# Will this change to a Trainium2 kernel pass its check?

The kernel runs 3 model parts in a row (gptneo, yuan, nllbd) on the 8 cores of one Trainium2 chip. It is written with Tile and Bass and kept as a source tree under src/, which a build step joins into one file. The check builds it, runs it in the instruction-level simulator with the race detector on, and compares the outputs with a reference. The source before the change passes.

## The change

~~~diff
--- a/src/common/exchange.py
+++ b/src/common/exchange.py
@@ -3,8 +3,10 @@
 LANDING = ["g_got", "y0", "y_mix", "y1", "n_got", "n_mixes", "n_parts", "y2"]
 def opened(core, slots):
     return core.tc.collective(replica_groups=[list(range(8))], sems=len(slots), shared_outs=[core.mem[n] for n in LANDING])
-def gather(core, out, own, arrived, sent, pattern):
-    core.cc.remote_dma_broadcast_einops(out, own, remote_sem=core.slot[arrived], local_sem=core.slot[sent], repeat=pattern)
-def scatter(core, out, parts, arrived, sent, pattern, sizes):
-    core.cc.remote_dma_broadcast_einops(out, parts, remote_sem=core.slot[arrived], local_sem=core.slot[sent], rearrange=pattern, sizes=sizes)
+def gather(core, out, own, arrived, sent):
+    slot = core.slot
+    core.cc.remote_dma_broadcast_einops(out, own, remote_sem=slot[arrived], local_sem=slot[sent], repeat="R p f -> S p R f")
+def scatter(core, out, parts, arrived, sent):
+    slot = core.slot
+    core.cc.remote_dma_broadcast_einops(out, parts, remote_sem=slot[arrived], local_sem=slot[sent], rearrange="R p S f -> S p R f")
 
--- /dev/null
+++ b/src/common/products.py
@@ -0,0 +1,10 @@
+def chain(core, acc, pairs, start=True, stop=True):
+    n = len(pairs)
+    for i, (a, b) in enumerate(pairs):
+        x = core.nc.tensor.matmul(acc, a, b, start=start and i == 0, stop=stop and i == n - 1)
+    return x
+def row(core, acc, bias, stop=False):
+    return core.nc.tensor.matmul(acc, core.mem["ones"][0:1, :], bias, start=True, stop=stop)
+def add(core, acc, terms, start=False, stop=False):
+    return chain(core, acc, [(core.mem["ident"], t) for t in terms], start, stop)
+
--- /dev/null
+++ b/src/common/softmax.py
@@ -0,0 +1,10 @@
+from src.common.types import ACT, ALU
+def exponentials(core, out, scores, shift, scale, total):
+    return core.nc.scalar.activation(out, scores, ACT.Exp, bias=shift, scale=scale, accum_out=total)
+def shares(core, parts, total, inverse, sem, at):
+    dve, s = core.nc.vector, core.sem[sem]
+    dve.reciprocal(inverse, total).then_inc(s, 1)
+    dve.wait_ge(s, at + 1)
+    for out, values in parts:
+        dve.tensor_scalar(out, values, inverse, None, ALU.mult).then_inc(s, 1)
+
--- /dev/null
+++ b/src/gptneo/config.py
@@ -0,0 +1,6 @@
+WIDTH = 2048
+HIDDEN = 8192 // 8
+EPS = 1e-5
+BLOCKS = WIDTH // 128
+UNITS = HIDDEN // 128
+
--- a/src/gptneo/norm.py
+++ b/src/gptneo/norm.py
@@ -2,12 +2,13 @@
 from src.common.norm import row_stats
 from src.common.types import ALU
 from src.common.vectors import ROWS, first
+from src.gptneo.config import EPS, WIDTH
 def run(core):
     nc, mem, sem = core.nc, core.mem, core.sem
     pe, act, dve = nc.tensor, nc.scalar, nc.vector
     small, xn = mem["small"], mem["g_xn"]
     dve.wait_ge(sem["g_in"], 16)
-    row_stats(core, mem["g_x"], 2048, 1e-5, small[:, 0:24], small[:, 24:26], small[:, 26:28], "g_norm", 0)
+    row_stats(core, mem["g_x"], WIDTH, EPS, small[:, 0:24], small[:, 24:26], small[:, 26:28], "g_norm", 0)
     dve.wait_ge(sem["g_norm"], 4)
     dve.tensor_scalar(xn, mem["g_x"], small[:, 24:25], small[:, 27:28], ALU.subtract, ALU.mult).then_inc(sem["g_xn"], 1)
     vectors.turn(core)
--- a/src/gptneo/reduce.py
+++ b/src/gptneo/reduce.py
@@ -1,24 +1,22 @@
+from src.common import products
+from src.common.exchange import ARRIVED, gather, scatter
 from src.common.vectors import WIDTHS, first
-from src.common.exchange import ARRIVED, gather, scatter
 def send_parts(core):
     sem, pool = core.sem, core.nc.gpsimd
     pool.wait_ge(sem["g_pa"], 2)
     pool.wait_ge(sem["g_pv"], 2)
-    scatter(core, core.mem["g_got"], core.mem["g_part"], "g_parts", "sent", "R p S f -> S p R f", None)
+    scatter(core, core.mem["g_got"], core.mem["g_part"], "g_parts", "sent")
 def run(core):
     nc, mem, sem = core.nc, core.mem, core.sem
     pe, dve, pool = nc.tensor, nc.vector, nc.gpsimd
-    acc, y0_own, y0 = mem["g_y0"], mem["y0_own"], mem["y0"]
+    acc, at = mem["g_y0"], first(WIDTHS, "gptneo_b_down")
     pe.wait_ge(sem["g_own"], 1)
-    at = first(WIDTHS, "gptneo_b_down")
-    pe.matmul(acc, mem["ident"], mem["x_own"], start=True, stop=False)
-    pe.matmul(acc, mem["ones"][0:1, :], mem["brow"][0:1, at : at + 256], start=False, stop=False)
+    products.row(core, acc, mem["brow"][0:1, at : at + 256])
+    products.add(core, acc, [mem["x_own"]])
     pe.wait_ge(sem["g_parts"], ARRIVED)
-    for r in range(8):
-        i = pe.matmul(acc, mem["ident"], mem["g_got"][:, r], start=False, stop=r == 7)
-    i.then_inc(sem["g_y0p"], 1)
+    products.add(core, acc, [mem["g_got"][:, r] for r in range(8)], stop=True).then_inc(sem["g_y0p"], 1)
     dve.wait_ge(sem["g_y0p"], 1)
-    dve.tensor_copy(y0_own, acc).then_inc(sem["g_y0"], 1)
+    dve.tensor_copy(mem["y0_own"], acc).then_inc(sem["g_y0"], 1)
     pool.wait_ge(sem["g_y0"], 1)
-    gather(core, y0, y0_own, "g_y0_all", "sent", "R p f -> S p R f")
+    gather(core, mem["y0"], mem["y0_own"], "g_y0_all", "sent")
 
--- a/src/nllbd/attend.py
+++ b/src/nllbd/attend.py
@@ -1,22 +1,7 @@
-from src.common.types import ACT, ALU, FREE
 from src.common.exchange import gather
-BLOCKS = (1, 3)
-FLIPPED = (2, 1)
-def queries(core, i):
-    nc, mem, sem = core.nc, core.mem, core.sem
-    pe, act, dve = nc.tensor, nc.scalar, nc.vector
-    if i == 0:
-        pe.wait_ge(sem["mask"], 2)
-        for h in range(2):
-            pe.matmul(mem[f"n_sc{h}"][:, :128], mem["ident"], mem["mask"], start=True, stop=False)
-    pe.wait_ge(sem["n_post"], (2, 6)[i])
-    for b, bank in ((0, "n_qp"), (1, "n_kp"))[: FLIPPED[i]]:
-        pe.transpose(mem[bank], mem["n_out"][:, 128 * b : 128 * b + 128], mem["ident"]).then_inc(sem["n_flip"], 1)
-    act.wait_ge(sem["n_flip"], 2 * i + 1)
-    act.activation(mem["n_qT"], mem["n_qp"], ACT.Copy, scale=0.125).then_inc(sem["n_flipe"], 1)
-    if i == 0:
-        dve.wait_ge(sem["n_flip"], 2)
-        dve.tensor_copy(mem["n_kT"], mem["n_kp"]).then_inc(sem["n_flipe"], 1)
+from src.common.softmax import exponentials, shares
+from src.common.types import FREE
+from src.nllbd.config import BLOCKS
 def run(core, i):
     nc, mem, sem = core.nc, core.mem, core.sem
     pe, act, dve, pool = nc.tensor, nc.scalar, nc.vector, nc.gpsimd
@@ -33,12 +18,11 @@
         dve.reduce_max(small[:, 32 + h : 33 + h], mem[f"n_sc{h}"][:, :n], FREE, negate=True).then_inc(sem["n_max"], 1)
     for h in range(2):
         act.wait_ge(sem["n_max"], 2 * i + h + 1)
-        act.activation(mem["n_p"][:, h, :n], mem[f"n_sc{h}"][:, :n], ACT.Exp, bias=small[:, 32 + h : 33 + h], accum_out=small[:, 34 + h : 35 + h]).then_inc(sem["n_exp"], 1)
+        exponentials(core, mem["n_p"][:, h, :n], mem[f"n_sc{h}"][:, :n], small[:, 32 + h : 33 + h], 1.0, small[:, 34 + h : 35 + h]).then_inc(sem["n_exp"], 1)
     for h in range(2):
         dve.wait_ge(sem["n_exp"], 2 * i + h + 1)
-        dve.reciprocal(small[:, 36 + h : 37 + h], small[:, 34 + h : 35 + h]).then_inc(sem["n_prob"], 1)
-        dve.wait_ge(sem["n_prob"], 4 * i + 2 * h + 1)
-        dve.tensor_scalar(mem["n_pb"][:, h, :n], mem["n_p"][:, h, :n], small[:, 36 + h : 37 + h], None, ALU.mult).then_inc(sem["n_prob"], 1)
+        part = (mem["n_pb"][:, h, :n], mem["n_p"][:, h, :n])
+        shares(core, [part], small[:, 34 + h : 35 + h], small[:, 36 + h : 37 + h], "n_prob", 4 * i + 2 * h)
         pe.wait_ge(sem["n_prob"], 4 * i + 2 * h + 2)
         for c in range(BLOCKS[i]):
             x = pe.transpose(mem[f"n_pt{h}"][:, c, :], mem["n_pb"][:, h, 128 * c : 128 * c + 128], mem["ident"])
@@ -59,5 +43,5 @@
         act.wait_ge(sem["sent"], 96)
     act.copy(mem["n_mix_own"], mem["n_mx"]).then_inc(sem["n_mixe"], 1)
     pool.wait_ge(sem["n_mixe"], i + 1)
-    gather(core, mem["n_mixes"], mem["n_mix_own"], ("n_mix_a", "n_mix_c")[i], "sent", "R p f -> S p R f")
+    gather(core, mem["n_mixes"], mem["n_mix_own"], ("n_mix_a", "n_mix_c")[i], "sent")
 
--- /dev/null
+++ b/src/nllbd/config.py
@@ -0,0 +1,12 @@
+EPS = 1e-5
+SCALE = 0.125
+SITES = ("a", "c", "m")
+WIDTH = {"a": 384, "c": 128, "m": 512}
+COL = {"a": 0, "c": 384, "m": 512}
+BIAS = {"a": "nllbd_b_q", "c": "nllbd_b_cq", "m": "nllbd_b_up"}
+PIECES = (((0, 256), (256, 384)), ((0, 128),), ((0, 256), (256, 512)))
+POSTS = (0, 4, 6, 10)
+US = (0, 2, 3)
+BLOCKS = (1, 3)
+BEFORE = (3, 5, 8)
+
--- a/src/nllbd/ffn.py
+++ b/src/nllbd/ffn.py
@@ -1,7 +1,6 @@
-from src.common.exchange import ARRIVED, gather, scatter
+from src.common.exchange import scatter
 from src.common.stream import RING, RING_NAMES
 from src.common.types import ACT, ALU
-from src.common.vectors import WIDTHS, first
 from src.nllbd.plan import W_DOWN
 def run(core):
     nc, mem, sem = core.nc, core.mem, core.sem
@@ -30,24 +29,5 @@
     dve.tensor_copy(part[:, 512:1024], mem["n_dn1"]).then_inc(sem["n_dnv"], 1)
     pool.wait_ge(sem["n_dna"], 1)
     pool.wait_ge(sem["n_dnv"], 1)
-    scatter(core, mem["n_parts"], mem["n_part"], "n_parts", "sent", "R p S f -> S p R f", None)
-def reduce(core):
-    nc, mem, sem = core.nc, core.mem, core.sem
-    pe, dve, pool = nc.tensor, nc.vector, nc.gpsimd
-    acc, at = mem["n_y"], first(WIDTHS, "nllbd_b_down")
-    pe.wait_ge(sem["n_xc"], 4)
-    pe.matmul(acc, mem["ones"][0:1, :], mem["brow"][0:1, at : at + 128], start=True, stop=False)
-    pe.matmul(acc, mem["ident"], mem["n_x_bf"], start=False, stop=False)
-    pe.wait_ge(sem["n_x"], 2)
-    pe.matmul(acc, mem["ident"], mem["n_x_lo"], start=False, stop=False)
-    pe.wait_ge(sem["n_parts"], ARRIVED)
-    for r in range(8):
-        x = pe.matmul(acc, mem["ident"], mem["n_parts"][:, r, :], start=False, stop=r == 7)
-    x.then_inc(sem["n_y2"], 1)
-    dve.wait_ge(sem["n_y2"], 1)
-    dve.tensor_copy(mem["n_y2_own"], acc).then_inc(sem["n_y2e"], 1)
-    pool.wait_ge(sem["n_y2e"], 1)
-    gather(core, mem["y2"], mem["n_y2_own"], "n_y2_all", "sent", "R p f -> S p R f")
-    dve.wait_ge(sem["n_y2_all"], ARRIVED)
-    pool.wait_ge(sem["sent"], 176)
+    scatter(core, mem["n_parts"], mem["n_part"], "n_parts", "sent")
 
--- a/src/nllbd/norm.py
+++ b/src/nllbd/norm.py
@@ -1,7 +1,7 @@
+from src.common import products
 from src.common.exchange import ARRIVED, gather
 from src.common.types import ACT, ALU, F32
-from src.nllbd.plan import COL, SITES, WIDTH
-BEFORE = (3, 5, 7)
+from src.nllbd.config import BEFORE, COL, EPS, PIECES, POSTS, SITES, US, WIDTH
 def send(core, i, x, x_bf):
     nc, mem, sem = core.nc, core.mem, core.sem
     pe, act, dve, pool = nc.tensor, nc.scalar, nc.vector, nc.gpsimd
@@ -17,10 +17,7 @@
     dve.bn_stats(pay.bitcast(F32)[:, 64:70], x).then_inc(sem["n_pay"], 1)
     pool.wait_ge(sem["n_paye"], i + 1)
     pool.wait_ge(sem["n_pay"], i + 1)
-    gather(core, mem["n_got"].bitcast(F32), pay.bitcast(F32), f"n_pay_{SITES[i]}", "sent", "R p f -> S p R f")
-PIECES = (((0, 256), (256, 384)), ((0, 128),), ((0, 256), (256, 512)))
-POSTS = (0, 4, 6, 10)
-US = (0, 2, 3)
+    gather(core, mem["n_got"].bitcast(F32), pay.bitcast(F32), f"n_pay_{SITES[i]}", "sent")
 def project(core, i):
     nc, mem, sem = core.nc, core.mem, core.sem
     pe, dve, pool = nc.tensor, nc.vector, nc.gpsimd
@@ -30,16 +27,14 @@
     dve.wait_ge(sem[f"n_pay_{site}"], ARRIVED)
     dve.bn_aggr(small[:, 16:18], got.bitcast(F32)[:, :, 64:70]).then_inc(sem["n_stat"], 1)
     dve.wait_ge(sem["n_stat"], 3 * i + 1)
-    dve.tensor_scalar(small[:, 18:19], small[:, 17:18], 1e-5, None, ALU.add).then_inc(sem["n_stat"], 1)
+    dve.tensor_scalar(small[:, 18:19], small[:, 17:18], EPS, None, ALU.add).then_inc(sem["n_stat"], 1)
     pool.wait_ge(sem["n_stat"], 3 * i + 2)
     pool.tensor_tensor(small[:, 19:20], small[:, 18:19], mem["half"], ALU.pow).then_inc(sem["n_stat"], 1)
     pe.wait_ge(sem[f"n_pay_{site}"], ARRIVED)
     dve.wait_ge(sem["n_rowe"], 2 * i + 2)
     for j, (a, b) in enumerate(PIECES[i]):
         at = POSTS[i] + 2 * j
-        for r in range(8):
-            x = pe.matmul(u[j][:, : b - a], got[:, r, 0:128], w[:, r, a:b], start=r == 0, stop=r == 7)
-        x.then_inc(sem["n_u"], 1)
+        products.chain(core, u[j][:, : b - a], [(got[:, r, 0:128], w[:, r, a:b]) for r in range(8)]).then_inc(sem["n_u"], 1)
         dve.wait_ge(sem["n_u"], US[i] + j + 1)
         dve.scalar_tensor_tensor(z[:, a:b], rows[:, 0, a:b], small[:, 16:17], u[j][:, : b - a], ALU.mult, ALU.subtract, reverse1=True).then_inc(sem["n_post"], 1)
         dve.wait_ge(sem["n_post"], at + 1)
--- a/src/nllbd/plan.py
+++ b/src/nllbd/plan.py
@@ -1,16 +1,13 @@
 from src.common.exchange import ARRIVED
+from src.nllbd.config import SITES
 from src.yuan.plan import NEXT, SOURCES
 SEMS = ["n_rows", "n_rowe", "n_mem", "n_meme", "n_pay", "n_payt", "n_paye", "n_payc", "n_stat", "n_u", "n_post"]
 SEMS += ["n_flip", "n_flipe", "n_sc", "n_max", "n_exp", "n_prob", "n_pt", "n_pte", "n_ptv", "n_mix", "n_mixe", "n_x", "n_xc", "n_xs"]
 SEMS += ["n_ht", "n_hida", "n_hidv", "n_dn", "n_dna", "n_dnv", "n_y2", "n_y2e"]
-SITES = ("a", "c", "m")
 SLOTS = [f"n_pay_{s}" for s in SITES] + ["n_mix_a", "n_mix_c", "n_parts", "n_y2_all"]
 MEM, W_CK, W_CV = (SOURCES + i for i in range(3))
 W_QKV, W_CQ = NEXT, NEXT + 4
 W_O, W_UP, W_CO, W_DOWN = (NEXT + i for i in (5, 6, 7, 8))
-WIDTH = {"a": 384, "c": 128, "m": 512}
-COL = {"a": 0, "c": 384, "m": 512}
-BIAS = {"a": "nllbd_b_q", "c": "nllbd_b_cq", "m": "nllbd_b_up"}
 def rows(core, n):
     return core.ins["nllbd_w_" + n][:, :].rearrange("(r p) n -> p r n", p=128)
 def sources(core):
--- a/src/nllbd/prepare.py
+++ b/src/nllbd/prepare.py
@@ -1,6 +1,7 @@
 from src.common.stream import RING, RING_NAMES
 from src.common.vectors import ROWS, WIDTHS, first
-from src.nllbd.plan import BIAS, COL, SITES, W_CQ, W_QKV, W_UP, WIDTH
+from src.nllbd.config import BIAS, COL, SITES, WIDTH
+from src.nllbd.plan import W_CQ, W_QKV, W_UP
 VECTORS = [(f"nllbd_g_{s}", f"nllbd_b_{s}") for s in SITES]
 def row(core, i, j):
     pe, act, mem, sem = core.nc.tensor, core.nc.scalar, core.mem, core.sem
--- /dev/null
+++ b/src/nllbd/queries.py
@@ -0,0 +1,19 @@
+from src.common.types import ACT
+from src.nllbd.config import SCALE
+FLIPPED = (2, 1)
+def run(core, i):
+    nc, mem, sem = core.nc, core.mem, core.sem
+    pe, act, dve = nc.tensor, nc.scalar, nc.vector
+    if i == 0:
+        pe.wait_ge(sem["mask"], 2)
+        for h in range(2):
+            pe.matmul(mem[f"n_sc{h}"][:, :128], mem["ident"], mem["mask"], start=True, stop=False)
+    pe.wait_ge(sem["n_post"], (2, 6)[i])
+    for b, bank in ((0, "n_qp"), (1, "n_kp"))[: FLIPPED[i]]:
+        pe.transpose(mem[bank], mem["n_out"][:, 128 * b : 128 * b + 128], mem["ident"]).then_inc(sem["n_flip"], 1)
+    act.wait_ge(sem["n_flip"], 2 * i + 1)
+    act.activation(mem["n_qT"], mem["n_qp"], ACT.Copy, scale=SCALE).then_inc(sem["n_flipe"], 1)
+    if i == 0:
+        dve.wait_ge(sem["n_flip"], 2)
+        dve.tensor_copy(mem["n_kT"], mem["n_kp"]).then_inc(sem["n_flipe"], 1)
+
--- /dev/null
+++ b/src/nllbd/reduce.py
@@ -0,0 +1,21 @@
+from src.common import products
+from src.common.exchange import ARRIVED, gather
+from src.common.vectors import WIDTHS, first
+def run(core):
+    nc, mem, sem = core.nc, core.mem, core.sem
+    pe, dve, pool = nc.tensor, nc.vector, nc.gpsimd
+    acc, at = mem["n_y"], first(WIDTHS, "nllbd_b_down")
+    pe.wait_ge(sem["n_xc"], 4)
+    products.row(core, acc, mem["brow"][0:1, at : at + 128])
+    products.add(core, acc, [mem["n_x_bf"]])
+    pe.wait_ge(sem["n_x"], 2)
+    products.add(core, acc, [mem["n_x_lo"]])
+    pe.wait_ge(sem["n_parts"], ARRIVED)
+    products.add(core, acc, [mem["n_parts"][:, r, :] for r in range(8)], stop=True).then_inc(sem["n_y2"], 1)
+    dve.wait_ge(sem["n_y2"], 1)
+    dve.tensor_copy(mem["n_y2_own"], acc).then_inc(sem["n_y2e"], 1)
+    pool.wait_ge(sem["n_y2e"], 1)
+    gather(core, mem["y2"], mem["n_y2_own"], "n_y2_all", "sent")
+    dve.wait_ge(sem["n_y2_all"], ARRIVED)
+    pool.wait_ge(sem["sent"], 176)
+
--- a/src/nllbd/residual.py
+++ b/src/nllbd/residual.py
@@ -1,3 +1,4 @@
+from src.common import products
 from src.common.exchange import ARRIVED
 from src.common.stream import RING, RING_NAMES
 from src.common.types import ALU
@@ -6,21 +7,15 @@
 def add(core, i):
     nc, mem, sem = core.nc, core.mem, core.sem
     pe, act, dve = nc.tensor, nc.scalar, nc.vector
-    acc, at = mem["n_y"], first(WIDTHS, ("nllbd_b_o", "nllbd_b_co")[i])
+    acc, load, at = mem["n_y"], (W_O, W_CO)[i], first(WIDTHS, ("nllbd_b_o", "nllbd_b_co")[i])
     pe.wait_ge(sem["n_xc"], 2 * i)
-    pe.matmul(acc, mem["ones"][0:1, :], mem["brow"][0:1, at : at + 128], start=True, stop=False)
-    if i == 0:
-        pe.matmul(acc, mem["ident"], mem["y1_own"][:, 0:128], start=False, stop=False)
-    else:
-        pe.wait_ge(sem["n_x"], 1)
-        pe.matmul(acc, mem["ident"], mem["n_x_bf"], start=False, stop=False)
-        pe.matmul(acc, mem["ident"], mem["n_x_lo"], start=False, stop=False)
-    load = (W_O, W_CO)[i]
+    products.row(core, acc, mem["brow"][0:1, at : at + 128])
+    pe.wait_ge(sem["n_x"], i)
+    products.add(core, acc, [mem["y1_own"][:, 0:128]] if i == 0 else [mem["n_x_bf"], mem["n_x_lo"]])
     pe.wait_ge(sem[RING_NAMES[load % RING]], 16 * (load // RING + 1))
     pe.wait_ge(sem[("n_mix_a", "n_mix_c")[i]], ARRIVED)
-    for r in range(8):
-        x = pe.matmul(acc, mem["n_mixes"][:, r, :], mem[("n_w_o", "n_w_co")[i]][:, r, :], start=False, stop=r == 7)
-    x.then_inc(sem["n_xs"], 1)
+    w = mem[("n_w_o", "n_w_co")[i]]
+    products.chain(core, acc, [(mem["n_mixes"][:, r, :], w[:, r, :]) for r in range(8)], start=False).then_inc(sem["n_xs"], 1)
     act.wait_ge(sem["n_xs"], i + 1)
     act.copy(mem["n_x_bf"], acc).then_inc(sem["n_xc"], 1)
     dve.wait_ge(sem["n_xc"], 2 * i + 1)
--- a/src/schedule.py
+++ b/src/schedule.py
@@ -1,9 +1,10 @@
 from src.common import consts, exchange, stream, vectors, warm
 from src.gptneo import down, norm, reduce, up
 from src.gptneo import plan as gptneo
-from src.nllbd import attend, ffn, prepare, residual, sources
+from src.nllbd import attend, ffn, prepare, queries, residual, sources
 from src.nllbd import norm as norms
 from src.nllbd import plan as nllbd
+from src.nllbd import reduce as total
 from src.yuan import keys, output, project, rotary, scores, softmax, values
 from src.yuan import plan as yuan
 SEMS = consts.NAMES + stream.RING_NAMES + vectors.NAMES + gptneo.SEMS + yuan.SEMS + nllbd.SEMS
@@ -60,7 +61,7 @@
     stream.issue(core, core.nc.scalar, nllbd.late(core, "a"), nllbd.W_O)
     prepare.row(core, 0, 1)
     norms.project(core, 0)
-    attend.queries(core, 0)
+    queries.run(core, 0)
     attend.run(core, 0)
     prepare.row(core, 1, 0)
     prepare.row(core, 1, 1)
@@ -71,7 +72,7 @@
     stream.issue(core, core.nc.scalar, nllbd.late(core, "c"), nllbd.W_CO)
     sources.values(core)
     norms.project(core, 1)
-    attend.queries(core, 1)
+    queries.run(core, 1)
     attend.run(core, 1)
     prepare.row(core, 2, 0)
     warm.run(core, 1, "warm", w)
@@ -84,5 +85,5 @@
     norms.project(core, 2)
     ffn.run(core)
     warm.run(core, 9, "n_rowp", w)
-    ffn.reduce(core)
+    total.run(core)
 
--- /dev/null
+++ b/src/yuan/config.py
@@ -0,0 +1,6 @@
+WIDTH = 2048
+BLOCKS = WIDTH // 128
+EPS = 1e-6
+SCALE = 0.088388348
+SETS, GROUPS, PAIRS = 2, 32, 4
+
--- a/src/yuan/output.py
+++ b/src/yuan/output.py
@@ -1,4 +1,5 @@
 import concourse.bass as bass
+from src.common import products
 from src.common.exchange import ARRIVED, gather
 from src.common.stream import RING, RING_NAMES
 from src.yuan.plan import W_O
@@ -17,14 +18,12 @@
     pe.wait_ge(sem["y_soft"], 16)
     pe.wait_ge(sem["n_ptv"], c)
     pe.wait_ge(sem["y_res"], 1)
-    pe.matmul(acc, mem["ident"], mem["y0_res"][:, c, :], start=True, stop=False)
+    products.add(core, acc, [mem["y0_res"][:, c, :]], start=True)
     pe.wait_ge(sem["y_mixes"], ARRIVED)
-    for k in range(16):
-        i = pe.matmul(acc, mix[:, k // 2, k % 2, :], w[:, k, :], start=False, stop=k == 15)
-    i.then_inc(sem["y_out"], 1)
+    products.chain(core, acc, [(mix[:, k // 2, k % 2, :], w[:, k, :]) for k in range(16)], start=False).then_inc(sem["y_out"], 1)
     dve.wait_ge(sem["y_out"], c + 1)
     dve.tensor_copy(mem["y1_own"][:, 128 * c : 128 * c + 128], acc).then_inc(sem["y_y1"], 1)
 def spread(core):
     core.nc.gpsimd.wait_ge(core.sem["y_y1"], 2)
-    gather(core, core.mem["y1"], core.mem["y1_own"], "y_y1_all", "sent", "R p f -> S p R f")
+    gather(core, core.mem["y1"], core.mem["y1_own"], "y_y1_all", "sent")
 
--- a/src/yuan/project.py
+++ b/src/yuan/project.py
@@ -1,8 +1,9 @@
-from src.common import flip
+from src.common import flip, products
 from src.common.exchange import ARRIVED
 from src.common.stream import RING, RING_NAMES
 from src.common.types import ACT, ALU
 from src.common.vectors import ROWS, first
+from src.yuan.config import BLOCKS, EPS, WIDTH
 from src.yuan.plan import W_QKV
 def run(core):
     nc, mem, sem = core.nc, core.mem, core.sem
@@ -13,7 +14,7 @@
     act.wait_ge(sem["g_y0_all"], ARRIVED)
     act.activation(mem["y_sq"], y0, ACT.Square, accum_out=small[:, 0:1]).then_inc(sem["y_norm"], 1)
     dve.wait_ge(sem["y_norm"], 1)
-    dve.tensor_scalar(small[:, 1:2], small[:, 0:1], 1.0 / 2048, 1e-6, ALU.mult, ALU.add).then_inc(sem["y_norm"], 1)
+    dve.tensor_scalar(small[:, 1:2], small[:, 0:1], 1.0 / WIDTH, EPS, ALU.mult, ALU.add).then_inc(sem["y_norm"], 1)
     pool.wait_ge(sem["y_norm"], 2)
     pool.tensor_tensor(small[:, 2:3], small[:, 1:2], mem["half"], ALU.pow).then_inc(sem["y_norm"], 1)
     for i in (W_QKV, W_QKV + 1):
@@ -22,12 +23,8 @@
     pe.wait_ge(sem["y_hTa"], 2)
     pe.wait_ge(sem["y_hTv"], 2)
     qk, v = mem["y_qk"].rearrange("p a b c -> p (a b c)"), mem["y_v"]
-    for k in range(16):
-        i = pe.matmul(qk, y0T[:, k, :], w[:, k, 0:2, :].rearrange("p a n -> p (a n)"), start=k == 0, stop=k == 15)
-    i.then_inc(sem["y_proj"], 1)
+    products.chain(core, qk, [(y0T[:, k, :], w[:, k, 0:2, :].rearrange("p a n -> p (a n)")) for k in range(BLOCKS)]).then_inc(sem["y_proj"], 1)
     i = W_QKV + 2
     pe.wait_ge(sem[RING_NAMES[i % RING]], 16 * (i // RING + 1))
-    for k in range(16):
-        i = pe.matmul(v, y0T[:, k, :], w[:, k, 2, :], start=k == 0, stop=k == 15)
-    i.then_inc(sem["y_proj"], 1)
+    products.chain(core, v, [(y0T[:, k, :], w[:, k, 2, :]) for k in range(BLOCKS)]).then_inc(sem["y_proj"], 1)
 
--- a/src/yuan/softmax.py
+++ b/src/yuan/softmax.py
@@ -1,5 +1,6 @@
-from src.common.types import ACT, ALU, FREE
-SCALE = 0.088388348
+from src.common.softmax import exponentials, shares
+from src.common.types import ALU, FREE
+from src.yuan.config import SCALE
 def run(core, s):
     nc, mem, sem = core.nc, core.mem, core.sem
     act, dve = nc.scalar, nc.vector
@@ -17,12 +18,9 @@
     dve.wait_ge(soft, at + 2)
     dve.tensor_scalar(small[:, 5:6], small[:, 4:5], -SCALE, None, ALU.mult).then_inc(soft, 1)
     act.wait_ge(soft, at + 3)
-    act.activation(p[:, 0:129], row[:, 0:129], ACT.Exp, bias=small[:, 5:6], scale=SCALE, accum_out=small[:, 6:7]).then_inc(sem["y_exp"], 1)
+    exponentials(core, p[:, 0:129], row[:, 0:129], small[:, 5:6], SCALE, small[:, 6:7]).then_inc(sem["y_exp"], 1)
     dve.wait_ge(sem["y_exp"], s + 1)
-    dve.reciprocal(small[:, 7:8], small[:, 6:7]).then_inc(soft, 1)
-    dve.wait_ge(soft, at + 4)
-    dve.tensor_scalar(pb, p[:, 0:128], small[:, 7:8], None, ALU.mult).then_inc(soft, 1)
-    dve.tensor_scalar(small[:, 8:9], p[:, 128:129], small[:, 7:8], None, ALU.mult).then_inc(soft, 1)
+    shares(core, [(pb, p[:, 0:128]), (small[:, 8:9], p[:, 128:129])], small[:, 6:7], small[:, 7:8], "y_soft", at + 3)
     dve.wait_ge(soft, at + 5)
     dve.transpose(pt.rearrange("p j g -> p (j g)"), pb).then_inc(soft, 1)
     dve.wait_ge(soft, at + 7)
--- a/src/yuan/values.py
+++ b/src/yuan/values.py
@@ -26,5 +26,5 @@
 def send(core):
     core.nc.gpsimd.wait_ge(core.sem["y_mix"], 2)
     own = core.mem["y_mix_own"].rearrange("p h b -> p (h b)")
-    gather(core, core.mem["y_mix"].rearrange("p r h b -> p r (h b)"), own, "y_mixes", "sent", "R p f -> S p R f")
+    gather(core, core.mem["y_mix"].rearrange("p r h b -> p r (h b)"), own, "y_mixes", "sent")
 
~~~

## Review

The diff moves constants into src/nllbd/config.py, and one value differs on the way: BEFORE was (3, 5, 7) in src/nllbd/norm.py and becomes (3, 5, 8). What does BEFORE gate in that file, on which engine and semaphore, and what follows the wait?

~~~text
$ cat -n src/nllbd/norm.py | sed -n '1,60p'
1	from src.common.exchange import ARRIVED, gather
2	from src.common.types import ACT, ALU, F32
3	from src.nllbd.plan import COL, SITES, WIDTH
4	BEFORE = (3, 5, 7)
5	def send(core, i, x, x_bf):
6	    nc, mem, sem = core.nc, core.mem, core.sem
7	    pe, act, dve, pool = nc.tensor, nc.scalar, nc.vector, nc.gpsimd
8	    pay = mem["n_pay"]
9	    for eng in (pe, dve):
10	        eng.wait_ge(*((sem["y_y1"], 1) if i == 0 else (sem["n_xc"], 2 * i - (eng is pe))))
11	    for eng in (act, dve):
12	        eng.wait_ge(sem["sent"], 16 * BEFORE[i])
13	    pe.transpose(mem["n_payp"], x_bf, mem["ident"]).then_inc(sem["n_payt"], 1)
14	    act.wait_ge(sem["gown"], 1)
15	    act.wait_ge(sem["n_payt"], i + 1)
16	    act.activation(pay[:, 0:128], mem["n_payp"], ACT.Copy, scale=mem["gown"][:, i : i + 1]).then_inc(sem["n_paye"], 1)
17	    dve.bn_stats(pay.bitcast(F32)[:, 64:70], x).then_inc(sem["n_pay"], 1)
18	    pool.wait_ge(sem["n_paye"], i + 1)
19	    pool.wait_ge(sem["n_pay"], i + 1)
20	    gather(core, mem["n_got"].bitcast(F32), pay.bitcast(F32), f"n_pay_{SITES[i]}", "sent", "R p f -> S p R f")
21	PIECES = (((0, 256), (256, 384)), ((0, 128),), ((0, 256), (256, 512)))
22	POSTS = (0, 4, 6, 10)
23	US = (0, 2, 3)
24	def project(core, i):
25	    nc, mem, sem = core.nc, core.mem, core.sem
26	    pe, dve, pool = nc.tensor, nc.vector, nc.gpsimd
27	    site = SITES[i]
28	    got, small, u, z = mem["n_got"], mem["small"], (mem["n_u0"], mem["n_u1"]), mem["n_z"]
29	    w, rows = mem[("n_w_qkv", "n_w_cq", "n_w_up")[i]], mem["n_rows"][:, :, COL[site] : COL[site] + WIDTH[site]]
30	    dve.wait_ge(sem[f"n_pay_{site}"], ARRIVED)
31	    dve.bn_aggr(small[:, 16:18], got.bitcast(F32)[:, :, 64:70]).then_inc(sem["n_stat"], 1)
32	    dve.wait_ge(sem["n_stat"], 3 * i + 1)
33	    dve.tensor_scalar(small[:, 18:19], small[:, 17:18], 1e-5, None, ALU.add).then_inc(sem["n_stat"], 1)
34	    pool.wait_ge(sem["n_stat"], 3 * i + 2)
35	    pool.tensor_tensor(small[:, 19:20], small[:, 18:19], mem["half"], ALU.pow).then_inc(sem["n_stat"], 1)
36	    pe.wait_ge(sem[f"n_pay_{site}"], ARRIVED)
37	    dve.wait_ge(sem["n_rowe"], 2 * i + 2)
38	    for j, (a, b) in enumerate(PIECES[i]):
39	        at = POSTS[i] + 2 * j
40	        for r in range(8):
41	            x = pe.matmul(u[j][:, : b - a], got[:, r, 0:128], w[:, r, a:b], start=r == 0, stop=r == 7)
42	        x.then_inc(sem["n_u"], 1)
43	        dve.wait_ge(sem["n_u"], US[i] + j + 1)
44	        dve.scalar_tensor_tensor(z[:, a:b], rows[:, 0, a:b], small[:, 16:17], u[j][:, : b - a], ALU.mult, ALU.subtract, reverse1=True).then_inc(sem["n_post"], 1)
45	        dve.wait_ge(sem["n_post"], at + 1)
46	        dve.wait_ge(sem["n_stat"], 3 * i + 3)
47	        dve.scalar_tensor_tensor(mem["n_out"][:, a:b], z[:, a:b], small[:, 19:20], rows[:, 1, a:b], ALU.mult, ALU.add).then_inc(sem["n_post"], 1)
~~~

BEFORE[i] times 16 is a wait on sem sent by the Activation and Vector engines before the payload tile n_pay is rewritten (lines 11 to 17). The third wait rises from 112 to 128. In what order does src/schedule.py, also in the diff, issue the sends, and are eight of them issued ahead of the third norms.send?

~~~text
$ cat -n src/schedule.py | sed -n '11,88p'
11	def run(core):
12	    gptneo.load_input(core)
13	    vectors.load(core)
14	    mem, sync = core.mem, core.nc.sync
15	    stream.issue(core, sync, gptneo.stream(core), gptneo.UP)
16	    stream.issue(core, sync, yuan.stream(core, sync.partition_id(), nllbd.sources(core), nllbd.projections(core)), gptneo.END)
17	    consts.build(core)
18	    pid = core.nc.gpsimd.partition_id()
19	    norm.run(core)
20	    gptneo.own_input(core, pid)
21	    vectors.own_gains(core, pid)
22	    consts.build_late(core)
23	    up.run(core)
24	    vectors.spread_turns(core)
25	    down.run(core)
26	    reduce.send_parts(core)
27	    keys.transpose(core, range(0, 8))
28	    reduce.run(core)
29	    output.residual(core, pid)
30	    keys.transpose(core, range(8, 16))
31	    warm.run(core, 16, "y_sc0", mem["y_k0"][:, 0, :])
32	    project.run(core)
33	    rotary.turn(core)
34	    rotary.flip(core)
35	    for n in range(16, 32):
36	        scores.cached(core, 0, [2 * n - 32, 2 * n - 31])
37	        keys.transpose(core, [n])
38	    scores.new(core)
39	    rotary.expand(core, 1)
40	    softmax.run(core, 0)
41	    scores.cached(core, 1, range(16))
42	    softmax.new_value(core, 0)
43	    sources.flip(core)
44	    scores.cached(core, 1, range(16, 32))
45	    sources.keys(core)
46	    values.run(core, 0, range(2))
47	    softmax.run(core, 1)
48	    values.close(core, 0)
49	    softmax.new_value(core, 1)
50	    values.run(core, 1, range(3))
51	    values.close(core, 1)
52	    values.send(core)
53	    prepare.row(core, 0, 0)
54	    warm.run(core, 3, "warm", core.mem["y_v1"][:, 0, :])
55	    output.run(core, 0)
56	    norms.send(core, 0, core.mem["y1_own"][:, 0:128], core.mem["y1_own"][:, 0:128])
57	def decode(core):
58	    mem = core.mem
59	    w = mem["n_w_qkv"].rearrange("p r n -> p (r n)")[:, 0:512]
60	    stream.issue(core, core.nc.scalar, nllbd.late(core, "a"), nllbd.W_O)
61	    prepare.row(core, 0, 1)
62	    norms.project(core, 0)
63	    attend.queries(core, 0)
64	    attend.run(core, 0)
65	    prepare.row(core, 1, 0)
66	    prepare.row(core, 1, 1)
67	    output.run(core, 1)
68	    residual.add(core, 0)
69	    norms.send(core, 1, mem["n_x"], mem["n_x_bf"])
70	    residual.keep(core, 0)
71	    stream.issue(core, core.nc.scalar, nllbd.late(core, "c"), nllbd.W_CO)
72	    sources.values(core)
73	    norms.project(core, 1)
74	    attend.queries(core, 1)
75	    attend.run(core, 1)
76	    prepare.row(core, 2, 0)
77	    warm.run(core, 1, "warm", w)
78	    residual.add(core, 1)
79	    norms.send(core, 2, mem["n_x"], mem["n_x_bf"])
80	    output.spread(core)
81	    residual.keep(core, 1)
82	    prepare.row(core, 2, 1)
83	    warm.run(core, 3, "warm", w)
84	    norms.project(core, 2)
85	    ffn.run(core)
86	    warm.run(core, 9, "n_rowp", w)
87	    ffn.reduce(core)
~~~

The printed order gives g_parts, g_y0, y_mixes, then three n_pay sends with the mix sends between them, and output.spread on line 80 comes after the third norms.send on line 79. Lines outside the diff may also raise sent. Which lines of src/ name sent, or call gather, scatter or another remote send?

~~~text
$ grep -rnE '"sent"|gather\(|scatter\(|remote_dma|local_sem|slot\[|ARRIVED =' src
src/main.py:26:        cc.wait_inc(core.slot["y_y1_all"], exchange.ARRIVED, acquire=[mem["y1"]])
src/gptneo/reduce.py:7:    scatter(core, core.mem["g_got"], core.mem["g_part"], "g_parts", "sent", "R p S f -> S p R f", None)
src/gptneo/reduce.py:23:    gather(core, y0, y0_own, "g_y0_all", "sent", "R p f -> S p R f")
src/nllbd/norm.py:12:        eng.wait_ge(sem["sent"], 16 * BEFORE[i])
src/nllbd/norm.py:20:    gather(core, mem["n_got"].bitcast(F32), pay.bitcast(F32), f"n_pay_{SITES[i]}", "sent", "R p f -> S p R f")
src/nllbd/ffn.py:33:    scatter(core, mem["n_parts"], mem["n_part"], "n_parts", "sent", "R p S f -> S p R f", None)
src/nllbd/ffn.py:50:    gather(core, mem["y2"], mem["n_y2_own"], "n_y2_all", "sent", "R p f -> S p R f")
src/nllbd/ffn.py:52:    pool.wait_ge(sem["sent"], 176)
src/nllbd/attend.py:59:        act.wait_ge(sem["sent"], 96)
src/nllbd/attend.py:62:    gather(core, mem["n_mixes"], mem["n_mix_own"], ("n_mix_a", "n_mix_c")[i], "sent", "R p f -> S p R f")
src/common/exchange.py:1:SLOTS = ["sent"]
src/common/exchange.py:2:ARRIVED = 16
src/common/exchange.py:6:def gather(core, out, own, arrived, sent, pattern):
src/common/exchange.py:7:    core.cc.remote_dma_broadcast_einops(out, own, remote_sem=core.slot[arrived], local_sem=core.slot[sent], repeat=pattern)
src/common/exchange.py:8:def scatter(core, out, parts, arrived, sent, pattern, sizes):
src/common/exchange.py:9:    core.cc.remote_dma_broadcast_einops(out, parts, remote_sem=core.slot[arrived], local_sem=core.slot[sent], rearrange=pattern, sizes=sizes)
src/yuan/output.py:29:    gather(core, core.mem["y1"], core.mem["y1_own"], "y_y1_all", "sent", "R p f -> S p R f")
src/yuan/values.py:29:    gather(core, core.mem["y_mix"].rearrange("p r h b -> p r (h b)"), own, "y_mixes", "sent", "R p f -> S p R f")
~~~

The grep gives the full list of senders in src/: all pass sent as local_sem, and src/nllbd/ffn.py line 52 ends with a wait of 176. Line 62 of src/nllbd/attend.py issues the mix send. Is that send outside any loop, so that each attend.run adds one, and what does the wait of 96 on line 59 cover?

~~~text
$ cat -n src/nllbd/attend.py | sed -n '20,63p'
20	def run(core, i):
21	    nc, mem, sem = core.nc, core.mem, core.sem
22	    pe, act, dve, pool = nc.tensor, nc.scalar, nc.vector, nc.gpsimd
23	    n, kT, small = 128 * BLOCKS[i], mem[("n_kT", "n_ckT")[i]], mem["small"]
24	    value = (lambda c: mem["n_out"][:, 256:384]) if i == 0 else (lambda c: mem["n_cv"][:, c, :])
25	    pe.wait_ge(sem["n_flipe"], (2, 3)[i])
26	    if i == 1:
27	        pe.wait_ge(sem["n_meme"], 5)
28	    for h in range(2):
29	        hs = slice(64 * h, 64 * h + 64)
30	        pe.matmul(mem[f"n_sc{h}"][:, :n], mem["n_qT"][hs, :], kT[hs, :], start=i == 1, stop=True).then_inc(sem["n_sc"], 1)
31	    for h in range(2):
32	        dve.wait_ge(sem["n_sc"], 2 * i + h + 1)
33	        dve.reduce_max(small[:, 32 + h : 33 + h], mem[f"n_sc{h}"][:, :n], FREE, negate=True).then_inc(sem["n_max"], 1)
34	    for h in range(2):
35	        act.wait_ge(sem["n_max"], 2 * i + h + 1)
36	        act.activation(mem["n_p"][:, h, :n], mem[f"n_sc{h}"][:, :n], ACT.Exp, bias=small[:, 32 + h : 33 + h], accum_out=small[:, 34 + h : 35 + h]).then_inc(sem["n_exp"], 1)
37	    for h in range(2):
38	        dve.wait_ge(sem["n_exp"], 2 * i + h + 1)
39	        dve.reciprocal(small[:, 36 + h : 37 + h], small[:, 34 + h : 35 + h]).then_inc(sem["n_prob"], 1)
40	        dve.wait_ge(sem["n_prob"], 4 * i + 2 * h + 1)
41	        dve.tensor_scalar(mem["n_pb"][:, h, :n], mem["n_p"][:, h, :n], small[:, 36 + h : 37 + h], None, ALU.mult).then_inc(sem["n_prob"], 1)
42	        pe.wait_ge(sem["n_prob"], 4 * i + 2 * h + 2)
43	        for c in range(BLOCKS[i]):
44	            x = pe.transpose(mem[f"n_pt{h}"][:, c, :], mem["n_pb"][:, h, 128 * c : 128 * c + 128], mem["ident"])
45	        x.then_inc(sem["n_pt"], 1)
46	    act.wait_ge(sem["n_pt"], 2 * i + 1)
47	    act.copy(mem["n_pT"][:, 0, : BLOCKS[i], :], mem["n_pt0"][:, : BLOCKS[i], :]).then_inc(sem["n_pte"], 1)
48	    dve.wait_ge(sem["n_pt"], 2 * i + 2)
49	    dve.tensor_copy(mem["n_pT"][:, 1, : BLOCKS[i], :], mem["n_pt1"][:, : BLOCKS[i], :]).then_inc(sem["n_ptv"], 1)
50	    pe.wait_ge(sem["n_post"], (4, 6)[i])
51	    for h in range(2):
52	        hs = slice(64 * h, 64 * h + 64)
53	        pe.wait_ge(sem[("n_pte", "n_ptv")[h]], i + 1)
54	        for c in range(BLOCKS[i]):
55	            x = pe.matmul(mem["n_mx"][hs, :], value(c)[:, hs], mem["n_pT"][:, h, c, :], start=c == 0, stop=c == BLOCKS[i] - 1)
56	    x.then_inc(sem["n_mix"], 1)
57	    act.wait_ge(sem["n_mix"], i + 1)
58	    if i == 1:
59	        act.wait_ge(sem["sent"], 96)
60	    act.copy(mem["n_mix_own"], mem["n_mx"]).then_inc(sem["n_mixe"], 1)
61	    pool.wait_ge(sem["n_mixe"], i + 1)
62	    gather(core, mem["n_mixes"], mem["n_mix_own"], ("n_mix_a", "n_mix_c")[i], "sent", "R p f -> S p R f")
~~~

All senders in src/ pass sent as local_sem, once per call site, but the amount one send adds on its own core is not yet shown. Where in the library is local_sem of remote_dma_broadcast_einops described, and by how much is it raised?

~~~text
$ grep -rnE 'local_sem|def remote_dma_broadcast' lib/concourse
(library or docs, not printed)
~~~

The mix send is outside the loops, so each attend.run adds one, and the wait of 96 guards the rewrite of n_mix_own. The library grep pointed to kernels/custom_comms/integration.py line 427, which multiplies the number of barrier signals by a property. What value does that property give?

~~~text
$ grep -rnE remote_dma_broadcast_local_sem_inc lib/concourse/bass.py
(nothing)
~~~

The send on line 29 of src/yuan/output.py was found by the grep. The schedule calls output.run twice, so the number of sends it adds matters. Is the y1 send confined to spread, and does output.run issue no send?

~~~text
$ cat -n src/yuan/output.py | sed -n '1,29p'
1	import concourse.bass as bass
2	from src.common.exchange import ARRIVED, gather
3	from src.common.stream import RING, RING_NAMES
4	from src.yuan.plan import W_O
5	def residual(core, pid):
6	    pool, mem, sem = core.nc.gpsimd, core.mem, core.sem
7	    pool.wait_ge(sem["g_y0_all"], ARRIVED)
8	    y0 = mem["y0"].rearrange("p r f -> p (r f)")
9	    for c in range(2):
10	        i = pool.tensor_copy(mem["y0_res"][:, c, :], y0[:, bass.ds(pid * 128 + 1024 * c, 128)])
11	    i.then_inc(sem["y_res"], 1)
12	def run(core, c):
13	    pe, dve, mem, sem = core.nc.tensor, core.nc.vector, core.mem, core.sem
14	    acc, mix, w = mem[f"y_y1{c}"], mem["y_mix"], mem[f"y_w_o{c}"]
15	    i = W_O[c]
16	    pe.wait_ge(sem[RING_NAMES[i % RING]], 16 * (i // RING + 1))
17	    pe.wait_ge(sem["y_soft"], 16)
18	    pe.wait_ge(sem["n_ptv"], c)
19	    pe.wait_ge(sem["y_res"], 1)
20	    pe.matmul(acc, mem["ident"], mem["y0_res"][:, c, :], start=True, stop=False)
21	    pe.wait_ge(sem["y_mixes"], ARRIVED)
22	    for k in range(16):
23	        i = pe.matmul(acc, mix[:, k // 2, k % 2, :], w[:, k, :], start=False, stop=k == 15)
24	    i.then_inc(sem["y_out"], 1)
25	    dve.wait_ge(sem["y_out"], c + 1)
26	    dve.tensor_copy(mem["y1_own"][:, 128 * c : 128 * c + 128], acc).then_inc(sem["y_y1"], 1)
27	def spread(core):
28	    core.nc.gpsimd.wait_ge(core.sem["y_y1"], 2)
29	    gather(core, core.mem["y1"], core.mem["y1_own"], "y_y1_all", "sent", "R p f -> S p R f")
~~~

The send on line 29 of src/yuan/values.py was found by the same grep. The schedule calls values.send once. Does values.run or values.close issue a further send, or does line 29 stand alone?

~~~text
$ cat -n src/yuan/values.py | sed -n '1,30p'
1	from src.common.exchange import gather
2	from src.common.stream import RING, RING_NAMES
3	from src.common.types import ALU
4	from src.yuan.plan import PARTS, V0, V1
5	def run(core, s, chunks):
6	    pe, mem, sem = core.nc.tensor, core.mem, core.sem
7	    acc, v, px = mem[f"y_mx{s}"], mem[f"y_v{s}"], mem["y_px"]
8	    if chunks[0] == 0:
9	        pe.wait_ge(sem["y_soft"], 8 * s + 8)
10	        pe.wait_ge(sem["y_qkv"], 2)
11	    for c in chunks:
12	        i = (V0, V1)[s] + c
13	        pe.wait_ge(sem[RING_NAMES[i % RING]], 16 * (i // RING + 1))
14	        for g in range(*PARTS[s][c]):
15	            for j in range(4):
16	                x = pe.matmul(acc[:, g::32], v[:, g, 128 * j : 128 * j + 128], px[:, s, g, j, :], start=g == j == 0, stop=j == 3, skip_group_check=True)
17	    if PARTS[s][chunks[-1]][1] == 32:
18	        x.then_inc(sem["y_mx"], 1)
19	def close(core, s):
20	    dve, mem, sem = core.nc.vector, core.mem, core.sem
21	    dve.wait_ge(sem["y_pv"], s + 1)
22	    dve.wait_ge(sem["y_mx"], s + 1)
23	    own = mem["y_mix_own"].rearrange("p h (s g l) -> p s h g l", s=2, l=2)[:, s]
24	    pv = mem["y_pv"][:, s].rearrange("p (h g l) -> p h g l", h=2, l=2)
25	    dve.tensor_tensor(own, mem[f"y_mx{s}"].rearrange("p (l h g) -> p h g l", l=2, h=2), pv, ALU.add).then_inc(sem["y_mix"], 1)
26	def send(core):
27	    core.nc.gpsimd.wait_ge(core.sem["y_mix"], 2)
28	    own = core.mem["y_mix_own"].rearrange("p h b -> p (h b)")
29	    gather(core, core.mem["y_mix"].rearrange("p r h b -> p r (h b)"), own, "y_mixes", "sent", "R p f -> S p R f")
~~~

The diff also rewrites src/nllbd/residual.py, where add(0) gains a wait of n_x for 0 and the bias row now opens the bank by a helper. Between attend.run(1) and norms.send(2), does residual.add or keep issue any send that raises sent, and does the rewritten matmul order stay equal?

~~~text
$ cat -n src/nllbd/residual.py | sed -n '1,50p'
1	from src.common.exchange import ARRIVED
2	from src.common.stream import RING, RING_NAMES
3	from src.common.types import ALU
4	from src.common.vectors import WIDTHS, first
5	from src.nllbd.plan import W_CO, W_O
6	def add(core, i):
7	    nc, mem, sem = core.nc, core.mem, core.sem
8	    pe, act, dve = nc.tensor, nc.scalar, nc.vector
9	    acc, at = mem["n_y"], first(WIDTHS, ("nllbd_b_o", "nllbd_b_co")[i])
10	    pe.wait_ge(sem["n_xc"], 2 * i)
11	    pe.matmul(acc, mem["ones"][0:1, :], mem["brow"][0:1, at : at + 128], start=True, stop=False)
12	    if i == 0:
13	        pe.matmul(acc, mem["ident"], mem["y1_own"][:, 0:128], start=False, stop=False)
14	    else:
15	        pe.wait_ge(sem["n_x"], 1)
16	        pe.matmul(acc, mem["ident"], mem["n_x_bf"], start=False, stop=False)
17	        pe.matmul(acc, mem["ident"], mem["n_x_lo"], start=False, stop=False)
18	    load = (W_O, W_CO)[i]
19	    pe.wait_ge(sem[RING_NAMES[load % RING]], 16 * (load // RING + 1))
20	    pe.wait_ge(sem[("n_mix_a", "n_mix_c")[i]], ARRIVED)
21	    for r in range(8):
22	        x = pe.matmul(acc, mem["n_mixes"][:, r, :], mem[("n_w_o", "n_w_co")[i]][:, r, :], start=False, stop=r == 7)
23	    x.then_inc(sem["n_xs"], 1)
24	    act.wait_ge(sem["n_xs"], i + 1)
25	    act.copy(mem["n_x_bf"], acc).then_inc(sem["n_xc"], 1)
26	    dve.wait_ge(sem["n_xc"], 2 * i + 1)
27	    dve.tensor_copy(mem["n_x"], acc).then_inc(sem["n_xc"], 1)
28	def keep(core, i):
29	    dve, mem, sem = core.nc.vector, core.mem, core.sem
30	    dve.wait_ge(sem["n_xc"], 2 * i + 2)
31	    dve.tensor_tensor(mem["n_x_lo"], mem["n_x"], mem["n_x_bf"], ALU.subtract).then_inc(sem["n_x"], 1)
~~~

src/main.py line 26 waits on the slot y_y1_all, and the slots of the sends are opened there. Does anything in src/main.py raise sent before or between the two parts of the schedule, or place the sends in loops?

~~~text
$ cat -n src/main.py | sed -n '1,45p'
1	from concourse.mybir import EngineType
2	from src import schedule
3	from src.common import exchange
4	from src.common.core import Core
5	ALL = ("core_a", "core_b", "hbm")
6	def input_shard_spec():
7	    cols, rows, vec = (None, ALL), (ALL, None), (ALL,)
8	    spec = {"gptneo_w_up": cols, "gptneo_b_up": vec, "gptneo_b_down": vec, "gptneo_w_down": rows}
9	    spec |= {f"yuan_w_{n}": cols for n in "qkv"}
10	    spec |= {f"yuan_{n}_past": (None, ALL, None, None) for n in "kv"}
11	    for n in ("q", "k", "v", "o", "cq", "ck", "cv", "co", "up", "down"):
12	        spec[f"nllbd_w_{n}"] = rows if n == "down" else cols
13	        spec[f"nllbd_b_{n}"] = vec
14	    return spec
15	def tile_stack_gptneo_yuan_nllbd_kernel(tc, ins, outs):
16	    nc = tc.nc
17	    core = Core(tc, ins, schedule.SEMS)
18	    mem = core.mem
19	    with exchange.opened(core, schedule.SLOTS) as cc:
20	        core.open(cc, schedule.SLOTS)
21	        with tc.tile_critical(name="layers"):
22	            schedule.run(core)
23	        with tc.tile_critical(name="decode", sync_engine=EngineType.Pool):
24	            schedule.decode(core)
25	        tc.no_sync_barrier()
26	        cc.wait_inc(core.slot["y_y1_all"], exchange.ARRIVED, acquire=[mem["y1"]])
27	    nc.sync.dma_start(outs[0][:, :], mem["y0"].rearrange("p r f -> p (r f)"))
28	    for c in range(2):
29	        half = outs[1][:, 1024 * c : 1024 * c + 1024].rearrange("p (r f) -> p r f", r=8)
30	        nc.sync.dma_start(half, mem["y1"][:, :, 128 * c : 128 * c + 128])
31	    nc.scalar.dma_start(outs[2][:, :], mem["y2"].rearrange("p r f -> p (r f)"))
~~~

The property has no line in bass.py, and output.run, values.run, values.close, residual.add, residual.keep and src/main.py issue no send in the lines printed; spread and values.send issue one each. What amount does the method at lib/concourse/bass.py line 811 give for the local increment of one send?

~~~text
$ cat -n lib/concourse/bass.py | sed -n '811,856p'
(library or docs, not printed)
~~~

Line 427 of integration.py uses a property for the amount per signal, and no line of bass.py holds it. Which library lines define it and with what number, so that the count of sent before the third payload send is settled?

~~~text
$ grep -rnE '(def |return |= ).*(broadcast_local_sem_inc|local_sem_inc|LOCAL_SEM_INC)|def remote_dma_broadcast_local_sem_inc|LOCAL_SEM_INC|local semaphore.*16' lib/concourse
(library or docs, not printed)
~~~

The library grep gave no number. The amount per send thus stays inferred from the eleven sends in src/ and the final wait of 176, which is 11 times 16. The question for the check is whether the wait of 128 ahead of the third payload send can be met.

## Verdict

1. The change mostly moves code and constants, but BEFORE[2] goes from 7 to 8, so norms.send(2) makes Activation and Vector wait for sent at 8 x 16 = 128 (src/nllbd/norm.py 11-12).
2. The complete grep of senders, ordered by src/schedule.py, gives: g_parts, g_y0, y_mixes, n_pay_a, n_mix_a, n_pay_c, n_mix_c. That is 7 sends, or 112, before norms.send(2). The eighth is n_pay_m itself; output.spread (line 80), n_parts and y2 follow.
3. Before, 112 covered these seven. Now Activation and Vector wait for the eighth send, but GpSimd issues it only after n_paye and n_pay reach 3 (norm.py 18-19), and those increments (16-17) stand behind the waits (11-12). The spread stands behind it on GpSimd. This is a cycle of waits.
4. The amount of 16 per send was not read in lib/; eleven sends against the final wait of 176 (ffn.py 52), and the 96 after six sends (attend.py 59), make it likely. This point is open, with small weight.
5. In residual.add, wait n_x at 0 is met at once if accepted; bias, residual and the eight products keep their order (residual.py 10-23). In gptneo/reduce.py the bias row now comes before x_own, a change of order in one sum; its effect was not worked through. The softmax helper keeps the n_prob counts (attend.py 39-42). The y_soft counts were not opened and stay open, with small weight.
6. The heaviest risk is step 3, and it comes out as a deadlock.

Forecast: deadlock.

## The check

~~~text
tile_stack_gptneo_yuan_nllbd.py: 40 modules, 1114 lines
E   concourse.bass_interp.DeadlockException: Deadlock detected!
Core 4 deadlocked waiting for Sem193 (collective_4_88), sem=0 is_ge 16 in I-2253
Core 4 deadlocked waiting for Sem162 (n_paye), sem=2 is_ge 3 in I-1933
Core 4 deadlocked waiting for Sem189 (collective_0_88), sem=112 is_ge 128 in I-1929
Core 4 deadlocked waiting for Sem189 (collective_0_88), sem=112 is_ge 128 in I-1931
Core 4 deadlocked waiting for Sem196 (collective_7_88), sem=0 is_ge 16 in I-1965
(cores stuck: [0, 1, 2, 3, 4, 5, 6, 7]; every core's waits and its program are in check.log)
1 failed
~~~

## Finding the cause

The check answered the open question: sent stands at 112 against 128 in I-1929 and I-1931, and n_paye stands at 2 against 3 in I-1933, so seven sends gave 16 each. Where in src/ is BEFORE defined and read, so that the patch touches each place?

~~~text
$ grep -rnE BEFORE src
src/nllbd/norm.py:4:from src.nllbd.config import BEFORE, COL, EPS, PIECES, POSTS, SITES, US, WIDTH
src/nllbd/norm.py:12:        eng.wait_ge(sem["sent"], 16 * BEFORE[i])
src/nllbd/config.py:11:BEFORE = (3, 5, 8)
~~~

The grep shows that BEFORE is set on line 11 of src/nllbd/config.py, imported on line 4 of src/nllbd/norm.py and read on its line 12. With the third entry back at 7, does the whole check pass, or does another part of the change show a fault?

The message names core 4 waiting for collective_0_88 at 112 against 128 in I-1929 and I-1931, and for n_paye at 2 against 3 in I-1933. These match norms.send(2): src/nllbd/norm.py line 12 makes Activation and Vector wait for 16 x BEFORE[2]. src/nllbd/config.py line 11 sets that entry to 8, where it was 7. Ahead of this point seven sends are issued: g_parts, g_y0, y_mixes, n_pay_a, n_mix_a, n_pay_c and n_mix_c, which is 7 x 16 = 112. The eighth is n_pay_m, which GpSimd issues only after n_paye and n_pay reach 3, and both increments stand behind the wait for 128. The y1 send of output.spread stands behind it on GpSimd, so no send can bring the missing 16.

~~~diff
--- a/src/nllbd/config.py
+++ b/src/nllbd/config.py
@@ -8,5 +8,5 @@
 POSTS = (0, 4, 6, 10)
 US = (0, 2, 3)
 BLOCKS = (1, 3)
-BEFORE = (3, 5, 8)
+BEFORE = (3, 5, 7)
 
~~~

The wait becomes 7 x 16 = 112, which the message shows as reached, so the third payload send should go out and the deadlock should end. The check likely passes. The reordered bias row in src/gptneo/reduce.py and the softmax helper were not compared with the reference and carry a small risk.

~~~text
tile_stack_gptneo_yuan_nllbd.py: 40 modules, 1114 lines
Relative error of output 0 in the simulator: 2.730e-03
Relative error of output 1 in the simulator: 3.998e-03
Relative error of output 2 in the simulator: 6.328e-03
1 passed
~~~

## Why

The change set BEFORE[2] in src/nllbd/config.py to 8, so line 12 of src/nllbd/norm.py made the Activation and Vector engines wait for 128 on sent in norms.send(2). Seven sends precede that point in the schedule, and the failed run showed the semaphore at 112 and n_paye at 2 against 3. The eighth send is n_pay_m: GpSimd issues it only after n_paye and n_pay reach 3, and both increments stand behind the wait for 128. Setting the entry back to 7, with no other edit, gave a passing run.

In these runs, the wait ahead of the third payload write held when it counted the seven sends issued before it, and deadlocked when it also counted the send that this write feeds.

Read before the verdict: src/nllbd/norm.py:1-60, src/schedule.py:11-88, src/nllbd/attend.py:20-63, src/yuan/output.py:1-29, src/yuan/values.py:1-30, src/nllbd/residual.py:1-50, src/main.py:1-45, lib/concourse/bass.py:811-856.
